# Will this change to a Trainium2 kernel pass its check?

The kernel runs 3 model parts in a row (gptneo, yuan, nllbd) on the 8 cores of one Trainium2 chip. It is written with Tile and Bass and kept as a source tree under src/, which a build step joins into one file. The check builds it, runs it in the instruction-level simulator with the race detector on, and compares the outputs with a reference. The source before the change passes.

## The change

~~~diff
--- a/src/common/arena.py
+++ b/src/common/arena.py
@@ -12,12 +12,14 @@
         ("hidt", [128, 8, 128], BF16), ("part", [128, 8, 256], BF16), ("parts", [128, 8, 256], BF16),
         ("b_up", [1, 1024], BF16),
     )),
+    (B + 40960, 512, (("y0sq", [128, 256], BF16),)),
     (A, 65536, (("kv", [128, 32, 1024], BF16),)),
     (B, 65536, (("kt", [128, 32, 1024], BF16),)),
+    (B, 2048, (("gb3", [6, 1024], BF16),)),
     (D, 24576, (("w_qkv", [128, 3, 8, 512], BF16),)),
     (D, 24576, (
         ("mem", [128, 3, 1024], BF16), ("memt", [128, 8, 384], BF16), ("w_ck", [128, 8, 128], BF16),
-        ("w_cv", [128, 8, 128], BF16), ("kct", [128, 384], BF16), ("vc", [128, 384], BF16), ("gb3f", [128, 6, 8], F32),
+        ("w_cv", [128, 8, 128], BF16), ("kct", [128, 384], BF16), ("vc", [128, 384], BF16),
         ("pick", [8, 8, 128], BF16), ("causal", [128, 128], BF16),
     )),
     (B, 65536, (
@@ -45,16 +47,16 @@
     (E + 24576, END - E - 24576, (
         ("ident", [128, 128], BF16), ("perm", [128, 128], BF16), ("unperm", [128, 128], BF16), ("ones", [1, 128], BF16), ("mhalf", [128, 1], F32),
         ("gb_rows", [32, 128], BF16), ("gb", [128, 32], F32), ("b_down", [1, 256], BF16),
-        ("g_next", [128, 2], BF16), ("g_next32", [128, 2], F32), ("stats", [128, 4, 6], F32), ("mv", [128, 2], F32),
-        ("rstd", [128, 1], F32), ("x_own", [128, 256], BF16), ("y0", [128, 256], BF16), ("y0sq", [128, 256], BF16),
+        ("g_next", [1, 256], BF16), ("turns", [1, 192], BF16), ("g_next32", [128, 2], F32), ("stats", [128, 4, 6], F32), ("mv", [128, 2], F32),
+        ("rstd", [128, 1], F32), ("x_own", [128, 256], BF16), ("y0", [128, 256], BF16),
         ("msg0", [128, 129], F32), ("msgs0", [128, 8, 129], F32), ("y0_all", [128, 8, 256], BF16),
-        ("w_o", [128, 16, 256], BF16), ("cos", [128, 128], BF16), ("sin", [128, 64], BF16),
+        ("w_o", [128, 16, 256], BF16), ("cos", [128, 128], F32), ("sin", [128, 64], F32),
         ("ms", [128, 1], F32), ("rs", [128, 1], F32), ("q16", [128, 256], BF16), ("v16", [128, 256], BF16),
         ("s_new", [128, 2], F32), ("p_new", [128, 2], F32), ("shift", [128, 2], F32), ("sum", [128, 2], F32), ("tot", [128, 2], F32),
         ("of8", [128, 8], F32), ("mask", [128, 128], F32), ("inv0", [128, 128], BF16), ("inv1", [128, 128], BF16),
         ("diag0", [128, 128], BF16), ("diag1", [128, 128], BF16),
         ("mixt", [128, 256], BF16), ("mixes", [128, 8, 256], BF16), ("y1", [128, 256], BF16),
-        ("gb3", [128, 6, 8], BF16), ("own3", [7, 128], BF16), ("wide3", [2, 1024], BF16), ("up3", [4, 128], BF16),
+        ("gb3f", [128, 6, 8], F32), ("own3", [7, 128], BF16), ("wide3", [2, 1024], BF16), ("up3", [4, 128], BF16),
     )),
 )
 def spots():
--- a/src/common/names.py
+++ b/src/common/names.py
@@ -4,7 +4,7 @@
 RING, LOAD = 8, 16
 SEMAPHORES = (
     *(f"ring{i}" for i in range(RING)),
-    "boot", "mask", "rows", "small", "cos", "sent",
+    "boot", "mask", "rows", "small", "cos", "vec_pe", "vec_dve", "sent",
     "n1_dve", "n1_pe", "n1_act", "up_pe", "up_act", "down_pe", "down_act", "down_dve",
     "sum_pe", "sum_act", "sum_dve",
     "got_parts", "got_y0t", "got_y0",
--- /dev/null
+++ b/src/common/vectors.py
@@ -0,0 +1,6 @@
+def columns(k, out, row, step, i):
+    n = row.shape[0]
+    return k.pe.matmul(out, row[:, i::step], k.at["ident"][0:n, 0:n])
+def spread(k, out, row):
+    return k.pe.matmul(out, k.at["ones"][:, :], row)
+
--- a/src/gptneo/config.py
+++ b/src/gptneo/config.py
@@ -4,8 +4,9 @@
 EPS = 1e-05
 X_LOADS = 0
 UP_LOADS = 2
-DOWN_LOADS = 18
-END_LOADS = 34
+END_UP = 18
+DOWN_LOADS = END_UP + 12
+END_LOADS = 46
 SHARDS = {
     "gptneo_w_up": (None, ("core_a", "core_b", "hbm")),
     "gptneo_b_up": (("core_a", "core_b", "hbm"),),
--- a/src/gptneo/finish.py
+++ b/src/gptneo/finish.py
@@ -1,6 +1,5 @@
 from src.common import exchange
 from src.common.names import ACT, BF16, OP
-from src.gptneo.load import SMALL
 def emit(k):
     at, sem = k.at, k.sem
     acc = k.bank[4][:, 0:256]
@@ -17,13 +16,12 @@
         at["y0sq"][:, :], at["y0"][:, :], ACT.Square, accum_out=at["msg0"][:, 128:129]
     ).then_inc(sem["sum_act"], 1)
     k.pe.wait_ge(sem["sum_dve"], 1)
+    k.pe.wait_ge(sem["vec_dve"], 4)
     for i in range(2):
         k.pe.transpose(
             k.bank16(5)[:, i * 128 : i * 128 + 128], at["y0"][:, i::2], at["ident"][:, :]
         ).then_inc(sem["sum_pe"], 1)
-    k.dve.wait_ge(sem["small"], 16 * SMALL)
-    k.dve.tensor_copy(at["g_next32"][:, :], at["g_next"][:, :]).then_inc(sem["sum_dve"], 1)
-    k.dve.wait_ge(sem["sum_dve"], 2)
+    k.dve.wait_ge(sem["vec_dve"], 3)
     k.dve.wait_ge(sem["sum_pe"], 3)
     for i in range(2):
         k.dve.tensor_scalar(
@@ -31,6 +29,6 @@
             at["g_next32"][:, i : i + 1], None, op0=OP.mult,
         ).then_inc(sem["sum_dve"], 1)
     k.pool.wait_ge(sem["sum_act"], 1)
-    k.pool.wait_ge(sem["sum_dve"], 4)
+    k.pool.wait_ge(sem["sum_dve"], 3)
     exchange.gather(k, at["msgs0"][:, :, :], at["msg0"][:, :], "got_y0t")
 
--- a/src/gptneo/load.py
+++ b/src/gptneo/load.py
@@ -1,13 +1,14 @@
 from concourse import bass
 from src.gptneo import config
 SMALL = 4
-def loads(k):
-    x, halves = k.ins["gptneo_x"][:, :], (slice(0, 1024), slice(1024, 2048))
-    up = k.ins["gptneo_w_up"][:, :].rearrange("(t p) n -> p t n", p=128)
-    down = k.ins["gptneo_w_down"][:, :].rearrange("(t p) n -> p t n", p=128)
-    out = [(k.at["x"][:, c], x[:, c], None) for c in halves]
-    out += [(k.at["w_up"][:, t, :], up[:, t, :], None) for t in range(16)]
-    return out + [(k.at["w_down"][:, j, c], down[:, j, c], None) for j in range(8) for c in halves]
+HALVES = slice(0, 1024), slice(1024, 2048)
+def up(k):
+    x, w = k.ins["gptneo_x"][:, :], k.ins["gptneo_w_up"][:, :].rearrange("(t p) n -> p t n", p=128)
+    out = [(k.at["x"][:, c], x[:, c], None) for c in HALVES]
+    return out + [(k.at["w_up"][:, t, :], w[:, t, :], None) for t in range(16)]
+def down(k):
+    w = k.ins["gptneo_w_down"][:, :].rearrange("(t p) n -> p t n", p=128)
+    return [(k.at["w_down"][:, j, c], w[:, j, c], None) for j in range(8) for c in HALVES]
 def rows(k):
     g, b = k.ins["gptneo_g_m"][:], k.ins["gptneo_b_m"][:]
     return [
@@ -20,7 +21,7 @@
     return [
         (k.at["b_up"][:, :], k.ins["gptneo_b_up"][:].unsqueeze(0)),
         (k.at["b_down"][:, :], k.ins["gptneo_b_down"][:].unsqueeze(0)),
-        (k.at["g_next"][:, :], k.ins["yuan_g_a"][:].rearrange("(p i) -> p i", i=2)),
+        (k.at["g_next"][:, :], k.ins["yuan_g_a"][:].unsqueeze(0)),
         (k.at["x_own"][:, :], x),
     ]
 
--- a/src/nllbd/load.py
+++ b/src/nllbd/load.py
@@ -3,8 +3,7 @@
     vec = lambda n: k.ins[f"nllbd_{n}"][:]
     out = []
     for u, n in enumerate(config.NORMS):
-        out.append((k.at["gb3"][:, 2 * u, :], vec(f"g_{n}").rearrange("(p t) -> p t", t=8)))
-        out.append((k.at["gb3"][:, 2 * u + 1, :], vec(f"b_{n}").rearrange("(p t) -> p t", t=8)))
+        out += [(k.at["gb3"][2 * u + i : 2 * u + i + 1, :], vec(f"{c}_{n}").unsqueeze(0)) for i, c in enumerate("gb")]
     out += [(k.at["own3"][i : i + 1, :], vec(n).unsqueeze(0)) for i, n in enumerate(config.OWN)]
     out += [(k.at["wide3"][i : i + 1, :], vec(n).unsqueeze(0)) for i, n in enumerate(config.WIDE)]
     return out + [(k.at["up3"][:, :], vec("b_up").rearrange("(j n) -> j n", n=128))]
--- a/src/nllbd/memory.py
+++ b/src/nllbd/memory.py
@@ -1,12 +1,10 @@
 from src.common import bias, pe
 from src.common.names import ACT, LOAD, RING
 from src.nllbd import config
-from src.nllbd.load import SMALL
 def emit(k):
     at, sem = k.at, k.sem
     for i in range(config.MEM_LOADS, config.MEM_LOADS + 5):
         k.pe.wait_ge(sem[f"ring{i % RING}"], LOAD * (i // RING + 1))
-    k.pe.wait_ge(sem["small3"], 16 * SMALL)
     k.pe.wait_ge(sem["pick"], 1)
     k.pe.wait_ge(sem["soft_act0"], 2)
     k.pe.wait_ge(sem["soft_act1"], 2)
@@ -41,6 +39,4 @@
     k.act.activation(at["kct"][:, :], keys, ACT.Copy).then_inc(sem["mem_act"], 1)
     k.dve.wait_ge(sem["mem_pe"], 5)
     k.dve.tensor_copy(at["vc"][:, :], k.bank[5][:, 0:384]).then_inc(sem["mem_dve"], 1)
-    k.dve.wait_ge(sem["small3"], 16 * SMALL)
-    k.dve.tensor_copy(at["gb3f"][:, :, :], at["gb3"][:, :, :]).then_inc(sem["mem_dve"], 1)
 
--- a/src/nllbd/norm.py
+++ b/src/nllbd/norm.py
@@ -12,9 +12,9 @@
         tiles = [at["h3"][:, t::8] for t in range(4 * half, 4 * half + 4)]
         pe.transposes(k, 6 + half, tiles).then_inc(sem["ln_pe"], 1)
     k.act.wait_ge(sem["ln_pe"], 2 * u + 1)
-    k.act.wait_ge(sem["mem_dve"], 3)
+    k.act.wait_ge(sem["vec_dve"], 4)
     k.dve.wait_ge(sem["ln_pe"], 2 * u + 2)
-    k.dve.wait_ge(sem["mem_dve"], 3)
+    k.dve.wait_ge(sem["vec_dve"], 4)
     for t in range(8):
         out, tile = at["ht3"][:, t, :], k.bank16(6 + t // 4)[:, t % 4 * 128 : t % 4 * 128 + 128]
         gain, shift = at["gb3f"][:, 2 * u, t : t + 1], at["gb3f"][:, 2 * u + 1, t : t + 1]
--- /dev/null
+++ b/src/nllbd/vectors.py
@@ -0,0 +1,14 @@
+from src.common import vectors
+from src.nllbd.load import SMALL
+def emit(k):
+    at, sem = k.at, k.sem
+    k.pe.wait_ge(sem["small3"], 16 * SMALL)
+    k.pe.wait_ge(sem["up_act"], 1)
+    for t in range(8):
+        mm = vectors.columns(k, k.bank[4][:, 256 + 6 * t : 262 + 6 * t], at["gb3"], 8, t)
+    mm.then_inc(sem["vec_pe"], 1)
+    k.dve.wait_ge(sem["vec_pe"], 2)
+    k.dve.tensor_copy(
+        at["gb3f"][:, :, :], k.bank[4][:, 256:304].rearrange("p (t u) -> p u t", u=6)
+    ).then_inc(sem["vec_dve"], 1)
+
--- a/src/schedule.py
+++ b/src/schedule.py
@@ -5,7 +5,8 @@
 from src.nllbd import finish as nllbd_finish
 from src.nllbd import load as nllbd_load
 from src.nllbd import norm as nllbd_norm
-from src.yuan import keys, output, project, rotate, scores, soft, values
+from src.nllbd import vectors as nllbd_vectors
+from src.yuan import keys, output, project, rotate, scores, soft, values, vectors
 from src.yuan import load as yuan_load
 def store(k):
     flat = [k.at[f"y{i}_all"][:, :, :].rearrange("p a c -> p (a c)") for i in range(3)]
@@ -17,7 +18,7 @@
 def gptneo_layer(k):
     stream.batch(k, "rows", load.rows(k), k.act)
     stream.batch(k, "small", load.small(k), k.act)
-    loads = load.loads(k) + yuan_load.projections(k) + yuan_load.keys(k) + nllbd_load.memory(k)
+    loads = load.up(k) + yuan_load.projections(k) + load.down(k) + yuan_load.keys(k) + nllbd_load.memory(k)
     stream.feed(k, 0, loads + yuan_load.values(k) + nllbd_load.loads(k))
     consts.make(k)
     norm.emit(k)
@@ -26,6 +27,8 @@
     consts.later(k)
     up.emit(k)
     down.emit(k)
+    vectors.emit(k)
+    nllbd_vectors.emit(k)
     finish.emit(k)
 def yuan_layer(k):
     project.emit(k)
--- a/src/yuan/config.py
+++ b/src/yuan/config.py
@@ -1,9 +1,9 @@
-from src.gptneo.config import END_LOADS as FIRST
+from src.gptneo.config import END_LOADS as FIRST, END_UP
 WIDTH, HEADS, DEPTH, PAST = 2048, 2, 128, 128
 COLS = WIDTH // 8
 EPS, SCALE = 1e-06, 0.088388348
-W_LOADS = FIRST
-KEY_LOADS = FIRST + 12
+W_LOADS = END_UP
+KEY_LOADS = FIRST
 END_KEYS = KEY_LOADS + 32
 VALUE_LOADS = END_KEYS + 5
 END_LOADS = VALUE_LOADS + 32
--- a/src/yuan/load.py
+++ b/src/yuan/load.py
@@ -9,16 +9,13 @@
     return out
 def keys(k):
     past = k.ins["yuan_k_past"][:, :, :, :]
-    return [(k.at["kv"][:, n, :], block(past, n), ("up_pe", 2) if n < 16 else ("down_pe", 4)) for n in range(32)]
+    return [(k.at["kv"][:, n, :], block(past, n), None if n else ("got_y0t", 16)) for n in range(32)]
 def values(k):
     past = k.ins["yuan_v_past"][:, :, :, :]
     return [(k.at["kv"][:, n, :], block(past, n), ("kt_pe", n + 1)) for n in range(32)]
 def small(k):
-    return [
-        (k.at["cos"][:, 0:64], k.ins["yuan_cos"][0:1, :].partition_broadcast(128)),
-        (k.at["cos"][:, 64:128], k.ins["yuan_cos"][0:1, :].partition_broadcast(128)),
-        (k.at["sin"][:, :], k.ins["yuan_sin"][0:1, :].partition_broadcast(128)),
-    ]
+    cos, sin = k.ins["yuan_cos"][0:1, :], k.ins["yuan_sin"][0:1, :]
+    return [(k.at["turns"][:, 64 * i : 64 * i + 64], src) for i, src in enumerate((cos, cos, sin))]
 def w_o(k):
     src = k.ins["yuan_w_o"][:, :].rearrange("(t p) n -> p t n", p=128)
     return [(k.at["w_o"][:, t : t + 4, :], src[:, t : t + 4, :]) for t in (0, 4, 8, 12)]
--- a/src/yuan/rotate.py
+++ b/src/yuan/rotate.py
@@ -16,7 +16,7 @@
 def emit(k):
     at, sem, d = k.at, k.sem, k.sem["rot_dve"]
     split = lambda name: at[name][:, :].rearrange("p (h t e) -> p h t e", h=2, t=2)
-    k.dve.wait_ge(sem["cos"], 48)
+    k.dve.wait_ge(sem["vec_dve"], 3)
     k.dve.wait_ge(sem["rms"], 3)
     k.dve.wait_ge(sem["qkv_pe"], 1)
     products(k, k.bank[3], at["turn1"][:, :].rearrange("p (h e) -> p h e", h=2), split("turn2"))
--- /dev/null
+++ b/src/yuan/vectors.py
@@ -0,0 +1,16 @@
+from src.common import vectors
+from src.gptneo.load import SMALL
+def emit(k):
+    at, sem = k.at, k.sem
+    k.pe.wait_ge(sem["small"], 16 * SMALL)
+    k.pe.wait_ge(sem["cos"], 48)
+    k.pe.wait_ge(sem["up_act"], 2)
+    vectors.spread(k, k.bank[5][:, 0:192], at["turns"][:, :])
+    for i in range(2):
+        mm = vectors.columns(k, k.bank[5][:, 192 + i : 193 + i], at["g_next"], 2, i)
+    mm.then_inc(sem["vec_pe"], 1)
+    k.dve.wait_ge(sem["vec_pe"], 1)
+    k.dve.tensor_copy(at["cos"][:, :], k.bank[5][:, 0:128]).then_inc(sem["vec_dve"], 1)
+    k.dve.tensor_copy(at["sin"][:, :], k.bank[5][:, 128:192]).then_inc(sem["vec_dve"], 1)
+    k.dve.tensor_copy(at["g_next32"][:, :], k.bank[5][:, 192:194]).then_inc(sem["vec_dve"], 1)
+
~~~

## Review

The diff moves gb3 to offset B, y0sq to B + 40960 and gb3f into the fixed block of src/common/arena.py, where it also adds turns and widens cos and sin to F32. Which bytes do these tiles get, which other tiles lie there, and does the fixed block still end before END?

~~~text
$ cat -n src/common/arena.py | sed -n '1,80p'
1	from math import prod
2	from src.common.names import BF16, F32
3	BASE, END = 16512, 229344
4	A = BASE
5	B = A + 65536
6	D = B + 65536
7	E = D + 24576
8	LANES = (
9	    (A, 65536, (("w_up", [128, 16, 1024], BF16), ("w_down", [128, 8, 2048], BF16))),
10	    (B + 40960, 24576, (
11	        ("x", [128, 2048], BF16), ("h", [128, 2048], BF16), ("ht", [128, 16, 128], BF16),
12	        ("hidt", [128, 8, 128], BF16), ("part", [128, 8, 256], BF16), ("parts", [128, 8, 256], BF16),
13	        ("b_up", [1, 1024], BF16),
14	    )),
15	    (A, 65536, (("kv", [128, 32, 1024], BF16),)),
16	    (B, 65536, (("kt", [128, 32, 1024], BF16),)),
17	    (D, 24576, (("w_qkv", [128, 3, 8, 512], BF16),)),
18	    (D, 24576, (
19	        ("mem", [128, 3, 1024], BF16), ("memt", [128, 8, 384], BF16), ("w_ck", [128, 8, 128], BF16),
20	        ("w_cv", [128, 8, 128], BF16), ("kct", [128, 384], BF16), ("vc", [128, 384], BF16), ("gb3f", [128, 6, 8], F32),
21	        ("pick", [8, 8, 128], BF16), ("causal", [128, 128], BF16),
22	    )),
23	    (B, 65536, (
24	        ("w_att", [128, 4, 8, 128], BF16), ("w_out", [128, 2, 8, 1024], BF16), ("w_up3", [128, 8, 512], BF16),
25	        ("w_down3", [128, 4, 1024], BF16),
26	    )),
27	    (A, 65536, (
28	        ("h3", [128, 1024], BF16), ("ht3", [128, 8, 128], BF16), ("stats3", [128, 2, 6], F32), ("mv3", [128, 2], F32),
29	        ("rstd3", [128, 1], F32), ("qkt", [128, 256], BF16), ("qct", [128, 128], BF16), ("v3", [128, 128], BF16),
30	        ("p3", [128, 2, 384], F32), ("pn3", [128, 2, 384], BF16), ("pt3", [128, 2, 384], BF16), ("shift3", [128, 2], F32),
31	        ("tot3", [128, 2], F32), ("mixt3", [128, 128], BF16), ("mixtc", [128, 128], BF16), ("x2", [128, 1024], F32),
32	        ("x3", [128, 1024], F32), ("hidt3", [128, 512], BF16), ("part3", [128, 8, 128], BF16), ("x3_own", [128, 128], F32),
33	        ("y2", [128, 128], BF16),
34	    )),
35	    (E, 8192, (*((f"turn{i}", [128, 256], F32) for i in (1, 2, 3, 4)),)),
36	    (E, 8192, (
37	        ("p0", [128, 128, 8], BF16), ("p1", [128, 128, 8], BF16), ("pd0", [128, 8, 128], BF16), ("pd1", [128, 8, 128], BF16),
38	    )),
39	    (E, 8192, (("y1_all", [128, 8, 256], BF16),)),
40	    (E + 8192, 16384, (("spread", [128, 8, 1024], BF16),)),
41	    (E + 8192, 16384, (
42	        ("mixes3", [128, 8, 128], BF16), ("mixesc", [128, 8, 128], BF16), ("parts3", [128, 8, 128], BF16),
43	        ("y2_all", [128, 8, 128], BF16),
44	    )),
45	    (E + 24576, END - E - 24576, (
46	        ("ident", [128, 128], BF16), ("perm", [128, 128], BF16), ("unperm", [128, 128], BF16), ("ones", [1, 128], BF16), ("mhalf", [128, 1], F32),
47	        ("gb_rows", [32, 128], BF16), ("gb", [128, 32], F32), ("b_down", [1, 256], BF16),
48	        ("g_next", [128, 2], BF16), ("g_next32", [128, 2], F32), ("stats", [128, 4, 6], F32), ("mv", [128, 2], F32),
49	        ("rstd", [128, 1], F32), ("x_own", [128, 256], BF16), ("y0", [128, 256], BF16), ("y0sq", [128, 256], BF16),
50	        ("msg0", [128, 129], F32), ("msgs0", [128, 8, 129], F32), ("y0_all", [128, 8, 256], BF16),
51	        ("w_o", [128, 16, 256], BF16), ("cos", [128, 128], BF16), ("sin", [128, 64], BF16),
52	        ("ms", [128, 1], F32), ("rs", [128, 1], F32), ("q16", [128, 256], BF16), ("v16", [128, 256], BF16),
53	        ("s_new", [128, 2], F32), ("p_new", [128, 2], F32), ("shift", [128, 2], F32), ("sum", [128, 2], F32), ("tot", [128, 2], F32),
54	        ("of8", [128, 8], F32), ("mask", [128, 128], F32), ("inv0", [128, 128], BF16), ("inv1", [128, 128], BF16),
55	        ("diag0", [128, 128], BF16), ("diag1", [128, 128], BF16),
56	        ("mixt", [128, 256], BF16), ("mixes", [128, 8, 256], BF16), ("y1", [128, 256], BF16),
57	        ("gb3", [128, 6, 8], BF16), ("own3", [7, 128], BF16), ("wide3", [2, 1024], BF16), ("up3", [4, 128], BF16),
58	    )),
59	)
60	def spots():
61	    out = {}
62	    for base, room, tensors in LANES:
63	        at = base
64	        for name, shape, dtype in tensors:
65	            out[name] = (at, shape, dtype)
66	            at += -(-prod(shape[1:]) * (4 if dtype == F32 else 2) // 32) * 32
67	        assert at <= base + room, (tensors[0][0], at - base, room)
68	    return out
69	def place(nc, name, offset, shape, dtype):
70	    return nc.alloc_sbuf_tensor_at(name, shape, dtype, offset=offset)
~~~

The fixed block starts at E + 24576, and its tiles with the diff add up to 32480 bytes of 32608, so it fits. Of the key loads, the diff gives a gate to load 0 alone, got_y0t 16. Where is got_y0t counted, and where do stream.feed, stream.batch and the semaphores small3, up_act and cos stand?

~~~text
$ grep -rnE 'got_y0t|small3|"cos"|def (feed|batch|gather|send)|stream\.(feed|batch)|"up_act"|"y0sq"' src
src/gptneo/down.py:7:        k.pe.wait_ge(sem["up_act"], 1 + j // 4)
src/gptneo/up.py:33:        ).then_inc(sem["up_act"], 1)
src/gptneo/finish.py:17:        at["y0sq"][:, :], at["y0"][:, :], ACT.Square, accum_out=at["msg0"][:, 128:129]
src/gptneo/finish.py:35:    exchange.gather(k, at["msgs0"][:, :, :], at["msg0"][:, :], "got_y0t")
src/nllbd/memory.py:9:    k.pe.wait_ge(sem["small3"], 16 * SMALL)
src/nllbd/memory.py:44:    k.dve.wait_ge(sem["small3"], 16 * SMALL)
src/schedule.py:18:    stream.batch(k, "rows", load.rows(k), k.act)
src/schedule.py:19:    stream.batch(k, "small", load.small(k), k.act)
src/schedule.py:21:    stream.feed(k, 0, loads + yuan_load.values(k) + nllbd_load.loads(k))
src/schedule.py:24:    stream.batch(k, "cos", yuan_load.small(k), k.pool)
src/schedule.py:25:    stream.batch(k, "small3", nllbd_load.small(k), k.pool)
src/schedule.py:35:    stream.batch(k, "w_o", yuan_load.w_o(k), k.pool)
src/common/arena.py:49:        ("rstd", [128, 1], F32), ("x_own", [128, 256], BF16), ("y0", [128, 256], BF16), ("y0sq", [128, 256], BF16),
src/common/arena.py:51:        ("w_o", [128, 16, 256], BF16), ("cos", [128, 128], BF16), ("sin", [128, 64], BF16),
src/common/stream.py:3:def feed(k, first, loads):
src/common/stream.py:10:def batch(k, sem, loads, engine):
src/common/names.py:7:    "boot", "mask", "rows", "small", "cos", "sent",
src/common/names.py:8:    "n1_dve", "n1_pe", "n1_act", "up_pe", "up_act", "down_pe", "down_act", "down_dve",
src/common/names.py:10:    "got_parts", "got_y0t", "got_y0",
src/common/names.py:14:    "small3", "pick", "causal", "mem_pe", "mem_act", "mem_dve", "ln", "ln_pe", "ln_act", "ln_dve", "proj_pe", "proj_act", "proj_dve",
src/common/exchange.py:3:def gather(k, out, src, sem):
src/yuan/project.py:6:    k.dve.wait_ge(sem["got_y0t"], exchange.ALL)
src/yuan/project.py:14:    k.pe.wait_ge(sem["got_y0t"], exchange.ALL)
src/yuan/rotate.py:6:    cos = at["cos"][:, :].unsqueeze(1).broadcast_to([128, 2, 128])
src/yuan/rotate.py:19:    k.dve.wait_ge(sem["cos"], 48)
src/yuan/load.py:18:        (k.at["cos"][:, 0:64], k.ins["yuan_cos"][0:1, :].partition_broadcast(128)),
src/yuan/load.py:19:        (k.at["cos"][:, 64:128], k.ins["yuan_cos"][0:1, :].partition_broadcast(128)),
~~~

Line 3 of src/common/stream.py defines feed, line 10 defines batch, and src/schedule.py:24-25 puts the cos and small3 batches on pool. On which queue and with which waits does feed issue the ring loads, so that one wait at key load 0 holds back the loads after it?

~~~text
$ cat -n src/common/stream.py | sed -n '1,30p'
1	from src.common.names import LOAD, RING
2	AHEAD = 6
3	def feed(k, first, loads):
4	    for i, (dst, src, gate) in enumerate(loads, first):
5	        if gate:
6	            k.sp.wait_ge(k.sem[gate[0]], gate[1])
7	        if i >= AHEAD:
8	            k.sp.wait_ge(k.sem[f"ring{(i - AHEAD) % RING}"], LOAD * ((i - AHEAD) // RING + 1))
9	        k.sp.dma_start(dst, src).then_inc(k.sem[f"ring{i % RING}"], LOAD)
10	def batch(k, sem, loads, engine):
11	    for dst, src in loads:
12	        engine.dma_start(dst, src).then_inc(k.sem[sem], 16)
~~~

Line 3 of src/common/exchange.py defines gather, and src/yuan/project.py:6 waits on got_y0t for exchange.ALL. On which engine does gather send, and how much is exchange.ALL?

~~~text
$ cat -n src/common/exchange.py | sed -n '1,40p'
1	ALL = 16
2	SENT = 16
3	def gather(k, out, src, sem):
4	    k.pool.remote_dma_broadcast_einops(out, src, k.sem[sem], k.sem["sent"], repeat="R p c -> S p R c")
5	def scatter(k, out, src, sem):
6	    k.pool.remote_dma_broadcast_einops(out, src, k.sem[sem], k.sem["sent"], rearrange="R p S c -> S p R c")
~~~

The grep placed up_act waits at src/gptneo/down.py:7, and the diff writes bank 4 columns 256 to 303 and bank 5 after down.emit. Which banks and columns does down.emit write, with which start flags, and who reads them under which waits?

~~~text
$ cat -n src/gptneo/down.py | sed -n '1,50p'
1	from src.common import exchange
2	from src.common.names import ACT, LOAD, RING
3	from src.gptneo import config
4	def emit(k):
5	    at, sem = k.at, k.sem
6	    for j in range(8):
7	        k.pe.wait_ge(sem["up_act"], 1 + j // 4)
8	        for n in range(4):
9	            i = config.DOWN_LOADS + 2 * j + n // 2
10	            if n % 2 == 0:
11	                k.pe.wait_ge(sem[f"ring{i % RING}"], LOAD * (i // RING + 1))
12	            mm = k.pe.matmul(
13	                k.bank[n][:, :], at["hidt"][:, j, :], at["w_down"][:, j, n * 512 : n * 512 + 512],
14	                start=j == 0, stop=j == 7,
15	            )
16	            if j == 7:
17	                mm.then_inc(sem["down_pe"], 1)
18	    for n in range(4):
19	        out = at["part"][:, 2 * n : 2 * n + 2, :].rearrange("p a c -> p (a c)")
20	        if n % 2 == 0:
21	            k.act.wait_ge(sem["down_pe"], n + 1)
22	            k.act.activation(out, k.bank[n][:, :], ACT.Copy).then_inc(sem["down_act"], 1)
23	        else:
24	            k.dve.wait_ge(sem["down_pe"], n + 1)
25	            k.dve.tensor_copy(out, k.bank[n][:, :]).then_inc(sem["down_dve"], 1)
26	    k.pool.wait_ge(sem["down_act"], 2)
27	    k.pool.wait_ge(sem["down_dve"], 2)
28	    exchange.scatter(k, at["parts"][:, :, :], at["part"][:, :, :], "got_parts")
~~~

The grep showed finish.py:17 writing y0sq and finish.py:35 the gather, and the diff drops a sum_dve increment there. In what order do pe, act, dve and pool use bank 4, bank 5 and the sum semaphores in this file?

~~~text
$ cat -n src/gptneo/finish.py | sed -n '1,40p'
1	from src.common import exchange
2	from src.common.names import ACT, BF16, OP
3	from src.gptneo.load import SMALL
4	def emit(k):
5	    at, sem = k.at, k.sem
6	    acc = k.bank[4][:, 0:256]
7	    k.pe.matmul(acc, at["perm"][:, :], at["x_own"][:, :], start=True, stop=False)
8	    k.pe.matmul(acc, at["ones"][:, :], at["b_down"][:, :], start=False, stop=False)
9	    k.pe.wait_ge(sem["got_parts"], exchange.ALL)
10	    for r in range(8):
11	        mm = k.pe.matmul(acc, at["perm"][:, :], at["parts"][:, r, :], start=False, stop=r == 7)
12	    mm.then_inc(sem["sum_pe"], 1)
13	    k.dve.wait_ge(sem["sum_pe"], 1)
14	    k.dve.tensor_copy(at["y0"][:, :], acc).then_inc(sem["sum_dve"], 1)
15	    k.act.wait_ge(sem["sum_dve"], 1)
16	    k.act.activation(
17	        at["y0sq"][:, :], at["y0"][:, :], ACT.Square, accum_out=at["msg0"][:, 128:129]
18	    ).then_inc(sem["sum_act"], 1)
19	    k.pe.wait_ge(sem["sum_dve"], 1)
20	    for i in range(2):
21	        k.pe.transpose(
22	            k.bank16(5)[:, i * 128 : i * 128 + 128], at["y0"][:, i::2], at["ident"][:, :]
23	        ).then_inc(sem["sum_pe"], 1)
24	    k.dve.wait_ge(sem["small"], 16 * SMALL)
25	    k.dve.tensor_copy(at["g_next32"][:, :], at["g_next"][:, :]).then_inc(sem["sum_dve"], 1)
26	    k.dve.wait_ge(sem["sum_dve"], 2)
27	    k.dve.wait_ge(sem["sum_pe"], 3)
28	    for i in range(2):
29	        k.dve.tensor_scalar(
30	            at["msg0"][:, i * 64 : i * 64 + 64].bitcast(BF16), k.bank16(5)[:, i * 128 : i * 128 + 128],
31	            at["g_next32"][:, i : i + 1], None, op0=OP.mult,
32	        ).then_inc(sem["sum_dve"], 1)
33	    k.pool.wait_ge(sem["sum_act"], 1)
34	    k.pool.wait_ge(sem["sum_dve"], 4)
35	    exchange.gather(k, at["msgs0"][:, :, :], at["msg0"][:, :], "got_y0t")
~~~

Lines 3 to 9 of stream.py showed feed issuing each load on sp in order, so the gate at key load 0 holds the later ones; finish.py:34 makes pool wait before the gather. Open hazards: gb3 under kt, y0sq over x, and bank 4 shared by acc and the vec copy. Which banks does up.emit use, and under which up_act counts are they read?

~~~text
$ cat -n src/gptneo/up.py | sed -n '1,40p'
1	from src.common.names import ACT, LOAD, RING
2	from src.gptneo import config
3	from src.gptneo.load import SMALL
4	def emit(k):
5	    at, sem = k.at, k.sem
6	    for t in range(16):
7	        i = config.UP_LOADS + t
8	        k.pe.wait_ge(sem[f"ring{i % RING}"], LOAD * (i // RING + 1))
9	        if t // 4 % 2 == 0:
10	            k.pe.wait_ge(sem["n1_act"], t // 8 * 4 + t % 4 + 1)
11	        else:
12	            k.pe.wait_ge(sem["n1_dve"], 12 + t // 8 * 4 + t % 4 + 1)
13	        for j in range(8):
14	            k.pe.matmul(
15	                k.bank[4 + j // 4][:, j % 4 * 128 : j % 4 * 128 + 128],
16	                at["w_up"][:, t, j * 128 : j * 128 + 128], at["ht"][:, t, :],
17	                start=t == 0 and j % 4 == 0, stop=False, skip_group_check=True,
18	            )
19	    k.pe.wait_ge(sem["small"], 16 * SMALL)
20	    for j in range(8):
21	        mm = k.pe.matmul(
22	            k.bank[4 + j // 4][:, j % 4 * 128 : j % 4 * 128 + 128],
23	            at["b_up"][:, j * 128 : j * 128 + 128], at["ones"][:, :],
24	            start=False, stop=j % 4 == 3, skip_group_check=True,
25	        )
26	        if j % 4 == 3:
27	            mm.then_inc(sem["up_pe"], 1)
28	    for half in range(2):
29	        k.act.wait_ge(sem["up_pe"], half + 1)
30	        k.act.activation(
31	            at["hidt"][:, 4 * half : 4 * half + 4, :], k.bank[4 + half][:, :].rearrange("p (j n) -> p j n", j=4),
32	            ACT.Gelu_apprx_tanh,
33	        ).then_inc(sem["up_act"], 1)
~~~

The down.py lines showed banks 0 to 3 written with explicit start and stop, while src/common/vectors.py of the diff gives neither flag. In the docs, is a bank shared by a PE write and a DVE read flagged?

~~~text
$ grep -rnE 'def matmul\(|start: bool|start=True|same (PSUM )?bank|bank (collision|conflict)|2KB|zero.?region|pending.zero' docs
(library or docs, not printed)
~~~

The finish.py lines showed sum_dve ending at 4 before the diff, and it ends at 3 after; mem_dve also loses one. Which other lines wait on sum_dve, mem_dve or kt_pe, and which lines use x, gb3f, g_next32, own3, wide3, up3 or the keys tile kt?

~~~text
$ grep -rnE '"(sum_dve|mem_dve|kt_pe|kt_act|kt_dve)"|at\["(x|gb3f|g_next32|own3|wide3|up3|kt|ident|ones)"\]' src
src/gptneo/norm.py:8:    norms.moments(k, at["x"], config.WIDTH, at["stats"], at["mv"], sem["n1_dve"], 0)
src/gptneo/norm.py:10:    norms.centre(k, at["h"], at["x"], config.WIDTH, at["mv"], at["rstd"][:, 0:1], sem["n1_dve"], 7, 4)
src/gptneo/norm.py:13:    k.pe.transpose(k.bank16(4)[:, 0:32], at["gb_rows"][:, :], at["ident"][0:32, 0:32]).then_inc(sem["n1_pe"], 1)
src/gptneo/norm.py:20:            k.bank16(t // 4)[:, t % 4 * 128 : t % 4 * 128 + 128], at["h"][:, t * 128 : t * 128 + 128], at["ident"][:, :]
src/gptneo/up.py:23:            at["b_up"][:, j * 128 : j * 128 + 128], at["ones"][:, :],
src/gptneo/finish.py:8:    k.pe.matmul(acc, at["ones"][:, :], at["b_down"][:, :], start=False, stop=False)
src/gptneo/finish.py:14:    k.dve.tensor_copy(at["y0"][:, :], acc).then_inc(sem["sum_dve"], 1)
src/gptneo/finish.py:15:    k.act.wait_ge(sem["sum_dve"], 1)
src/gptneo/finish.py:19:    k.pe.wait_ge(sem["sum_dve"], 1)
src/gptneo/finish.py:22:            k.bank16(5)[:, i * 128 : i * 128 + 128], at["y0"][:, i::2], at["ident"][:, :]
src/gptneo/finish.py:25:    k.dve.tensor_copy(at["g_next32"][:, :], at["g_next"][:, :]).then_inc(sem["sum_dve"], 1)
src/gptneo/finish.py:26:    k.dve.wait_ge(sem["sum_dve"], 2)
src/gptneo/finish.py:31:            at["g_next32"][:, i : i + 1], None, op0=OP.mult,
src/gptneo/finish.py:32:        ).then_inc(sem["sum_dve"], 1)
src/gptneo/finish.py:34:    k.pool.wait_ge(sem["sum_dve"], 4)
src/gptneo/load.py:8:    out = [(k.at["x"][:, c], x[:, c], None) for c in halves]
src/nllbd/norm.py:15:    k.act.wait_ge(sem["mem_dve"], 3)
src/nllbd/norm.py:17:    k.dve.wait_ge(sem["mem_dve"], 3)
src/nllbd/norm.py:20:        gain, shift = at["gb3f"][:, 2 * u, t : t + 1], at["gb3f"][:, 2 * u + 1, t : t + 1]
src/nllbd/mlp.py:17:            k, k.bank[0][:, j * 128 : j * 128 + 128], [bias.along_partitions(k, at["up3"], j, slice(0, 128))],
src/nllbd/project.py:11:    return pe.chain(k, out, [bias.along_partitions(k, at["own3"], row, ALL)], start=False)
src/nllbd/project.py:19:    pairs.append(bias.along_columns(k, at["own3"], 2, ALL))
src/nllbd/merge.py:8:        pairs = [bias.along_columns(k, at["wide3"], u, cols)]
src/nllbd/merge.py:9:        pairs += [(at["ident"][:, :], x[:, cols])] if u == 0 else []
src/nllbd/memory.py:22:            k.dve.tensor_copy(out, tile).then_inc(sem["mem_dve"], 1)
src/nllbd/memory.py:27:    k.pe.wait_ge(sem["mem_dve"], 1)
src/nllbd/memory.py:32:        row = bias.along_partitions(k, at["own3"], 4, everything)
src/nllbd/memory.py:37:        pairs.append(bias.along_columns(k, at["own3"], 5, everything))
src/nllbd/memory.py:43:    k.dve.tensor_copy(at["vc"][:, :], k.bank[5][:, 0:384]).then_inc(sem["mem_dve"], 1)
src/nllbd/memory.py:45:    k.dve.tensor_copy(at["gb3f"][:, :, :], at["gb3"][:, :, :]).then_inc(sem["mem_dve"], 1)
src/nllbd/finish.py:12:    pe.chain(k, acc, [bias.along_columns(k, at["own3"], 6, slice(0, 128))], stop=False)
src/nllbd/finish.py:14:    pairs = [(at["ident"][:, :], at["parts3"][:, r, :]) for r in range(8)]
src/nllbd/attend.py:12:            mm = pe.chain(k, k.bank[2 + h][:, 0:keys], [(at["ident"][:, :], at["causal"][:, :])], start=False)
src/nllbd/load.py:8:    out += [(k.at["own3"][i : i + 1, :], vec(n).unsqueeze(0)) for i, n in enumerate(config.OWN)]
src/nllbd/load.py:9:    out += [(k.at["wide3"][i : i + 1, :], vec(n).unsqueeze(0)) for i, n in enumerate(config.WIDE)]
src/nllbd/load.py:10:    return out + [(k.at["up3"][:, :], vec("b_up").rearrange("(j n) -> j n", n=128))]
src/common/bias.py:4:        k.at["pick"][:, :, :], k.at["ident"][0:8, 0:8].unsqueeze(2).broadcast_to([8, 8, 128])
src/common/names.py:9:    "sum_pe", "sum_act", "sum_dve",
src/common/names.py:11:    "kt_pe", "kt_act", "kt_dve", "rms", "qkv_pe", "qkv_act", "rot_dve", "qt_pe", "spread",
src/common/names.py:14:    "small3", "pick", "causal", "mem_pe", "mem_act", "mem_dve", "ln", "ln_pe", "ln_act", "ln_dve", "proj_pe", "proj_act", "proj_dve",
(59 lines in all)
~~~

Every up.py use of bank 4 lies before up_act 1 and of bank 5 before up_act 2, so the vec matmuls are clear of hidt. Open: does the PE write of acc in bank 4 while DVE reads columns 256 to 303 count as a collision, by columns or by whole bank, and does the simulator stop?

~~~text
$ cat -n docs/trainium-docs/memories/02-psum.md | sed -n '164,218p'
(library or docs, not printed)
~~~

The page 02-psum.md, lines 187 to 206, says unordered accesses of two engines to one bank and quadrant raise PsumBankConflict whatever their bytes, and that Tile orders accesses bank by bank on its own, while raw bacc kernels have to place their own semaphores. How does src/ make k.bank, with Tile tensors or with raw PSUM banks?

~~~text
$ grep -rnE 'psum|\.bank\b *=|bank16|Bass\(|Bacc|[Tt]ile(Context|_ctx)|tile\.|\bimport\b.*(bass|tile|bacc)|race|def (pe|act|dve|pool|sp)\b' src/common
src/common/kit.py:10:        self.bank = [tc.nc.alloc_psum_tensor(f"bank{i}", [128, 512], names.F32) for i in range(8)]
src/common/kit.py:12:    def bank16(self, i):
src/common/pe.py:7:        mm = k.pe.transpose(k.bank16(bank)[:, n * 128 : n * 128 + 128], tile, k.at["ident"][:, :])
~~~

Line 206 of 02-psum.md names PsumBankConflict as the race detector's error. Which lines of the library declare it?

~~~text
$ grep -rnE 'PsumBankConflict|psum_bank_conflict|bank conflict|class .*Race|PSUM bank.*(race|order)' lib/concourse
(library or docs, not printed)
~~~

Line 10 of src/common/kit.py makes eight raw PSUM tensors with nc.alloc_psum_tensor, and race_detector.pyi:44 declares PsumBankConflict as a RaceCondition; those lines did not show whether it tests order or time, nor whether Tile adds order to raw tensors. Does the run report bank 4, where PE writes acc while DVE still copies gb3f?

## Verdict

1. The diff puts gb3 columns into bank 4, columns 256 to 303, and has DVE copy them to gb3f; finish.emit follows. Before, bank 4 had no DVE read between up.emit and acc.
2. finish.py:6-8 starts acc in bank 4, columns 0 to 255, on PE with no wait after the vec matmuls. The diff's PE wait on vec_dve 4 comes only before the transposes into bank 5, so it closes bank 5, not bank 4.
3. got_parts (finish.py:9) does not help: its pool waits are down_act 2 and down_dve 2 (down.py:26-27), and DVE increments down_dve before the vec copies. The matmuls of lines 7-8 precede even that wait.
4. 02-psum.md:187-206 counts by bank and quadrant, whatever the columns.
5. Closed: the fixed block needs 32480 of 32608 bytes. Key load 0 waits for got_y0t 16 on sp, and stream.py:4-9 issues later loads behind it; the gather (finish.py:33-35) follows sum_pe, hence the down matmuls. finish.py:34 was the last sum_dve wait shown, and the diff lowers it to 3. up.py:28-33 covers hidt with up_act.
6. Open, weighed low: gb3 under kt and y0sq over x, whose kt writers were not read; the projection gates; 19 lines of one grep not shown.
7. The heaviest risk is bank 4: PE write and DVE read unordered, likely PsumBankConflict, a data race.

Forecast: data race.

## The check

~~~text
tile_stack_gptneo_yuan_nllbd.py: 39 modules, 1034 lines
E   concourse.bass_interp.WorkerRaceCondition: Worker process crashed during simulation: 1 (exit code 1), 2 (exit code 1), 3 (exit code 1), 4 (exit code 1), 5 (exit code 1), 6 (exit code 1), 7 (exit code 1), 8 (exit code 1)
E   Worker 1 raised bass_rust.PsumBankConflict: PSUM bank conflict (core 0): DVE READ(bank4) and the earlier PE WRITE(bank4) both use PSUM bank 4, partitions 0-31, and nothing orders them: the earlier instruction is PE instruction #198 and engine DVE is only synchronized with PE instructions through #196. Two engines may not access one 2048-byte PSUM bank within the same 32-partition quadrant at the same time, reads included and whether or not their bytes overlap (here partitions 0-127 on PE and 0-127 on DVE): the bank is one single-ported RAM per partition and the hardware does not arbitrate. On trn2 the NEFF runs to completion and NRT reports TRAINIUM_NC_ERROR_TYPE_PSUM_COLLISION (NRT_EXEC_COMPLETED_WITH_ERR, code 1004), a colliding read can return corrupted data and a colliding Activation or DVE write is mostly dropped; measured for every pairing of a PE write, an Activation read or write and a DVE read or write in one block, clean across quadrants and across banks. Order the two with a semaphore wait, or put them on different banks. (neuron-cc's scheduler fences such pairs, in a 
E   Prior Instruction I-910 :  PE Matmult out=[dt.float32@bank4_set:[[512, 128], [1, 256]]] in=[dt.bfloat16@timed_kernel/b_down_162_set:[[256, 1], [1, 256]], dt.bfloat16@timed_kernel/ones_158_set:[[128, 1], [1, 128]]] start_tensor_calc=False stop_tensor_calc=False tile_size=(32, 128) tile_position=(0, 0)  layer=timed_kernel
E   Current Instruction I-908 : DVE TensorCopy wait:S[vec_pe]>=2 out=[dt.float32@timed_kernel/gb3f_195_set:[[48, 128], [1, 48]]] in=[dt.float32@bank4_set+256:[[512, 128], [1, 6], [6, 8]]]  update:S[vec_dve]++1 layer=timed_kernel
E   Prior WRITE AP: PhysicalAccessPattern(ap=[[512, 128], [1, 256]], offset=0, dtype=dt.float32, dynamic_ap_info=None, memref='bank4', memsetref='bank4_set', shape_register=None, bass_ap=None)
E   Current READ AP: PhysicalAccessPattern(ap=[[512, 128], [1, 6], [6, 8]], offset=256, dtype=dt.float32, dynamic_ap_info=None, memref='bank4', memsetref='bank4_set', shape_register=None, bass_ap=None)
E   Prior Instruction Traceback:
E     File "test_sim_stack_gptneo_yuan_nllbd.py", line 1161, in test_tile_stack_gptneo_yuan_nllbd
E       _rtest()
E     File "test_sim_stack_gptneo_yuan_nllbd.py", line 867, in test_tile_stack_gptneo_yuan_nllbd
E       _ret = tile_stack_gptneo_yuan_nllbd_kernel(tc, ins, outs)
E     File "src/main.py:13, in tile_stack_gptneo_yuan_nllbd_kernel
E       schedule__run(k)
E     File "src/schedule.py:77, in schedule__run
E       schedule__gptneo_layer(k)
E     File "src/schedule.py:32, in schedule__gptneo_layer
E       gptneo_finish__emit(k)
E     File "src/gptneo/finish.py:7, in gptneo_finish__emit
E       k.pe.matmul(acc, at["ones"][:, :], at["b_down"][:, :], start=False, stop=False)
E   Current Instruction Traceback:
E     File "test_sim_stack_gptneo_yuan_nllbd.py", line 1161, in test_tile_stack_gptneo_yuan_nllbd
E       _rtest()
E     File "test_sim_stack_gptneo_yuan_nllbd.py", line 867, in test_tile_stack_gptneo_yuan_nllbd
E       _ret = tile_stack_gptneo_yuan_nllbd_kernel(tc, ins, outs)
E     File "src/main.py:13, in tile_stack_gptneo_yuan_nllbd_kernel
E       schedule__run(k)
E     File "src/schedule.py:77, in schedule__run
E       schedule__gptneo_layer(k)
E     File "src/schedule.py:31, in schedule__gptneo_layer
E       nllbd_vectors__emit(k)
E     File "src/nllbd/vectors.py:11, in nllbd_vectors__emit
E       k.dve.tensor_copy(
E   (The other workers' errors are in this exception's `raised`, and on stderr.)
1 failed
~~~

## Finding the cause

The run did report bank 4: DVE instruction I-908 of src/nllbd/vectors.py:11 reads it with nothing to order it against the PE matmul I-910 of src/gptneo/finish.py:7, which writes it, and DVE is synchronized only through PE instruction 196. Where in the changed finish.emit does the vec_dve wait stand against the three groups of acc matmuls?

~~~text
$ cat -n src/gptneo/finish.py | sed -n '1,36p'
1	from src.common import exchange
2	from src.common.names import ACT, BF16, OP
3	def emit(k):
4	    at, sem = k.at, k.sem
5	    acc = k.bank[4][:, 0:256]
6	    k.pe.matmul(acc, at["perm"][:, :], at["x_own"][:, :], start=True, stop=False)
7	    k.pe.matmul(acc, at["ones"][:, :], at["b_down"][:, :], start=False, stop=False)
8	    k.pe.wait_ge(sem["got_parts"], exchange.ALL)
9	    for r in range(8):
10	        mm = k.pe.matmul(acc, at["perm"][:, :], at["parts"][:, r, :], start=False, stop=r == 7)
11	    mm.then_inc(sem["sum_pe"], 1)
12	    k.dve.wait_ge(sem["sum_pe"], 1)
13	    k.dve.tensor_copy(at["y0"][:, :], acc).then_inc(sem["sum_dve"], 1)
14	    k.act.wait_ge(sem["sum_dve"], 1)
15	    k.act.activation(
16	        at["y0sq"][:, :], at["y0"][:, :], ACT.Square, accum_out=at["msg0"][:, 128:129]
17	    ).then_inc(sem["sum_act"], 1)
18	    k.pe.wait_ge(sem["sum_dve"], 1)
19	    k.pe.wait_ge(sem["vec_dve"], 4)
20	    for i in range(2):
21	        k.pe.transpose(
22	            k.bank16(5)[:, i * 128 : i * 128 + 128], at["y0"][:, i::2], at["ident"][:, :]
23	        ).then_inc(sem["sum_pe"], 1)
24	    k.dve.wait_ge(sem["vec_dve"], 3)
25	    k.dve.wait_ge(sem["sum_pe"], 3)
26	    for i in range(2):
27	        k.dve.tensor_scalar(
28	            at["msg0"][:, i * 64 : i * 64 + 64].bitcast(BF16), k.bank16(5)[:, i * 128 : i * 128 + 128],
29	            at["g_next32"][:, i : i + 1], None, op0=OP.mult,
30	        ).then_inc(sem["sum_dve"], 1)
31	    k.pool.wait_ge(sem["sum_act"], 1)
32	    k.pool.wait_ge(sem["sum_dve"], 3)
33	    exchange.gather(k, at["msgs0"][:, :, :], at["msg0"][:, :], "got_y0t")
~~~

The message puts the conflict between the vec copy and acc, and a moved PE wait must not make a cycle. Which lines of src/ increment or wait on vec_pe and vec_dve, and on which engines?

~~~text
$ grep -rnE '"vec_(pe|dve)"' src
src/gptneo/finish.py:19:    k.pe.wait_ge(sem["vec_dve"], 4)
src/gptneo/finish.py:24:    k.dve.wait_ge(sem["vec_dve"], 3)
src/nllbd/norm.py:15:    k.act.wait_ge(sem["vec_dve"], 4)
src/nllbd/norm.py:17:    k.dve.wait_ge(sem["vec_dve"], 4)
src/nllbd/vectors.py:9:    mm.then_inc(sem["vec_pe"], 1)
src/nllbd/vectors.py:10:    k.dve.wait_ge(sem["vec_pe"], 2)
src/nllbd/vectors.py:13:    ).then_inc(sem["vec_dve"], 1)
src/common/names.py:7:    "boot", "mask", "rows", "small", "cos", "vec_pe", "vec_dve", "sent",
src/yuan/vectors.py:11:    mm.then_inc(sem["vec_pe"], 1)
src/yuan/vectors.py:12:    k.dve.wait_ge(sem["vec_pe"], 1)
src/yuan/vectors.py:13:    k.dve.tensor_copy(at["cos"][:, :], k.bank[5][:, 0:128]).then_inc(sem["vec_dve"], 1)
src/yuan/vectors.py:14:    k.dve.tensor_copy(at["sin"][:, :], k.bank[5][:, 128:192]).then_inc(sem["vec_dve"], 1)
src/yuan/vectors.py:15:    k.dve.tensor_copy(at["g_next32"][:, :], k.bank[5][:, 192:194]).then_inc(sem["vec_dve"], 1)
src/yuan/rotate.py:19:    k.dve.wait_ge(sem["vec_dve"], 3)
~~~

Bank order aside, the kt writers over gb3 and y0sq stayed unread before the run. Which lines of src/yuan write or read kt and kv, and which waits and increments of kt_pe, kt_act, kt_dve and got_y0t stand around them?

~~~text
$ grep -rnE 'kt_(pe|act|dve)|"k[tv]"|got_y0t' src/yuan
src/yuan/values.py:20:                at["kv"][:, 16 * h + g, r * 128 : r * 128 + 128], weights[:, :, g, :],
src/yuan/project.py:6:    k.dve.wait_ge(sem["got_y0t"], exchange.ALL)
src/yuan/project.py:14:    k.pe.wait_ge(sem["got_y0t"], exchange.ALL)
src/yuan/scores.py:6:    k.pe.wait_ge(sem["kt_dve" if n % 2 else "kt_act"], n // 2 + 1)
src/yuan/scores.py:12:                at["spread"][:, 4 * h + j, m * 32 : m * 32 + 32], at["kt"][:, n, f * 128 : f * 128 + 128],
src/yuan/load.py:12:    return [(k.at["kv"][:, n, :], block(past, n), None if n else ("got_y0t", 16)) for n in range(32)]
src/yuan/load.py:15:    return [(k.at["kv"][:, n, :], block(past, n), ("kt_pe", n + 1)) for n in range(32)]
src/yuan/keys.py:7:    k.pe.wait_ge(sem["kt_dve" if n % 2 else "kt_act"], n // 2)
src/yuan/keys.py:8:    tiles = [at["kv"][:, n, r * 128 : r * 128 + 128] for r in range(8)]
src/yuan/keys.py:9:    pe.transposes(k, 6 + n % 2, tiles).then_inc(sem["kt_pe"], 1)
src/yuan/keys.py:10:    out = at["kt"][:, n, :].rearrange("p (f r c) -> p f r c", f=8, r=8)
src/yuan/keys.py:13:        k.dve.wait_ge(sem["kt_pe"], n + 1)
src/yuan/keys.py:14:        k.dve.tensor_copy(out, tile).then_inc(sem["kt_dve"], 1)
src/yuan/keys.py:16:        k.act.wait_ge(sem["kt_pe"], n + 1)
src/yuan/keys.py:17:        k.act.activation(out, tile, ACT.Copy).then_inc(sem["kt_act"], 1)
~~~

The wait on vec_dve 4 stands at finish.py:19, after the acc matmuls of lines 6, 7 and 10; vec_dve is incremented on DVE and vec_pe on PE before finish.emit; the kt writers of keys.py wait for kt_pe. Does moving the wait ahead of line 6 cure the bank 4 conflict and pass the check?

The message names a PsumBankConflict in bank 4: PE matmul I-910 (src/gptneo/finish.py:7) writes acc, columns 0 to 255, and DVE tensor_copy I-908 (src/nllbd/vectors.py:11) reads columns 256 to 303 for gb3f. DVE starts on vec_pe 2, which PE raises at vectors.py:9; PE then runs straight into finish.py:6-7 with no wait, so the copy and the acc matmuls are unordered. The change placed the vec_dve 4 wait at finish.py:19, after the acc matmuls, where it protects the bank 5 transposes but not bank 4. Moving it before line 6 covers both banks. It closes no cycle: the four DVE copies need vec_pe 1 and 2, raised by PE earlier, and DVE reaches them without waiting for sum_pe.

~~~diff
--- a/src/gptneo/finish.py
+++ b/src/gptneo/finish.py
@@ -3,6 +3,7 @@
 def emit(k):
     at, sem = k.at, k.sem
     acc = k.bank[4][:, 0:256]
+    k.pe.wait_ge(sem["vec_dve"], 4)
     k.pe.matmul(acc, at["perm"][:, :], at["x_own"][:, :], start=True, stop=False)
     k.pe.matmul(acc, at["ones"][:, :], at["b_down"][:, :], start=False, stop=False)
     k.pe.wait_ge(sem["got_parts"], exchange.ALL)
@@ -16,7 +17,6 @@
         at["y0sq"][:, :], at["y0"][:, :], ACT.Square, accum_out=at["msg0"][:, 128:129]
     ).then_inc(sem["sum_act"], 1)
     k.pe.wait_ge(sem["sum_dve"], 1)
-    k.pe.wait_ge(sem["vec_dve"], 4)
     for i in range(2):
         k.pe.transpose(
             k.bank16(5)[:, i * 128 : i * 128 + 128], at["y0"][:, i::2], at["ident"][:, :]
~~~

The check likely passes: PE enters acc in bank 4 only after the fourth DVE copy has ended, the bank 5 transposes stay behind the same wait, and no count changes, so neither a conflict nor a stall is expected.

~~~text
tile_stack_gptneo_yuan_nllbd.py: 39 modules, 1034 lines
Relative error of output 0 in the simulator: 2.730e-03
Relative error of output 1 in the simulator: 4.034e-03
Relative error of output 2 in the simulator: 6.542e-03
1 passed
~~~

The fix was run again with one part left out at a time (lines of the changed kernel):
- src/gptneo/finish.py:6: needed; without it: E   concourse.bass_interp.WorkerRaceCondition: Worker process crashed during simulation: 1 (exit code 1), 2 (exit code 1), 3 (exit code 1), 4 (exit code 1), 5 (exit code 1), 6 (exit code 1), 7 (exit c
- src/gptneo/finish.py:19: not needed, the check passes without it.

What is left of the fix, which passes:

~~~diff
--- a/src/gptneo/finish.py
+++ b/src/gptneo/finish.py
@@ -3,6 +3,7 @@
 def emit(k):
     at, sem = k.at, k.sem
     acc = k.bank[4][:, 0:256]
+    k.pe.wait_ge(sem["vec_dve"], 4)
     k.pe.matmul(acc, at["perm"][:, :], at["x_own"][:, :], start=True, stop=False)
     k.pe.matmul(acc, at["ones"][:, :], at["b_down"][:, :], start=False, stop=False)
     k.pe.wait_ge(sem["got_parts"], exchange.ALL)
~~~

## Why

The change has DVE copy gb3f out of bank 4, columns 256 to 303 (src/nllbd/vectors.py:11), once vec_pe reaches 2. PE went on to the acc matmuls in columns 0 to 255 (src/gptneo/finish.py:6-7) without waiting for that copy; its vec_dve 4 wait came later, before the bank 5 transposes. The run raised PsumBankConflict between the copy and the matmul of finish.py:7. One added wait on vec_dve 4 ahead of acc made the check pass, with the later wait kept or removed. In the source before the change and the passing versions, PE started acc after waiting for the bank 4 reads made since up.emit's matmuls (up_act for ACT, vec_dve for the added copy); in the version that raised the conflict, the wait for the copy followed acc, though the columns were disjoint.

Read before the verdict: src/common/arena.py:1-80, src/common/stream.py:1-30, src/common/exchange.py:1-40, src/gptneo/down.py:1-50, src/gptneo/finish.py:1-40, src/gptneo/up.py:1-40, docs/trainium-docs/memories/02-psum.md:164-218.
